# Will this change to a Trainium2 kernel pass its check?

The kernel runs 3 model parts in a row (qformer, siglip, santa) on the 8 cores of one Trainium2 chip. It is written with Tile and Bass and kept as a source tree under src/, which a build step joins into one file. The check builds it, runs it in the instruction-level simulator with the race detector on, and compares the outputs with a reference. The source before the change passes.

## The change

~~~diff
--- a/src/common/exchange.py
+++ b/src/common/exchange.py
@@ -31,6 +31,13 @@
             self.c.remote_dma(place(rank), given, remote_sem=self.sem[name], **self._to(arm, 0))
             if not rank:
                 self.c.wait_inc(self.sem[name], 4 * 16 + 4 * 8, acquire=[got])
+    def within_pair(self, name, got, given):
+        for arm in self.k.tc.SwitchCoreId([POOL], n=128):
+            rank = arm.logical % 8
+            e = rank % 2
+            for h in (1 - e, e):
+                self.c.remote_dma(got[:, e, :], given[h][:], remote_sem=self.sem[name], **self._to(arm, rank - e + h))
+        self.c.wait_inc(self.sem[name], 2 * 16, acquire=[got[:]])
     def on_first(self, engine):
         for arm in self.k.tc.SwitchCoreId([engine], n=128):
             if not arm.logical % 8:
--- a/src/common/norm.py
+++ b/src/common/norm.py
@@ -25,13 +25,12 @@
     if callable(x):
         near, total = view(norm.near, own), x
         dve.wait(*ready)
-        pe.wait(dve.did(total(near)))
+        ready = [dve.did(total(near))]
         x, a = total(None)
         dve.wait(dve.did(a))
-    else:
-        pe.wait(*ready)
     if fill:
         fill.pop(0)(s)
+    pe.wait(*ready)
     a = pe.did(chain(nc, mean, [(ones[:], near[:, j, :]) for j in [*range(own), *range(twice)]]))
     dve.wait(a)
     centered = dve.did(nc.vector.scalar_tensor_tensor(cen, over(mean, own), -1.0 / (128 * n), x, ALU.mult, ALU.add))
@@ -57,4 +56,6 @@
     dve.wait(a, g)
     for lo, hi in zip(cuts, cuts[1:]):
         emit(lo, hi, out[:, lo:hi, :], over(rstd, hi - lo))
+    if fill:
+        fill.pop(0)(s)
 
--- a/src/common/setup.py
+++ b/src/common/setup.py
@@ -35,6 +35,7 @@
         s.pool.settle()
         s.pool.did(nc.gpsimd.memset(k.stack4.raw[:], 0.0))
     k.act_pid = act.partition_id()
+    qformer_load.memory(k, p, k.stream)
     qformer_load.norm_vectors(k, k.stack2)
     more_vectors(k, "vectors2", act, k.stack2)
 def more_vectors(k, name, queue, stack, extra=()):
--- a/src/main.py
+++ b/src/main.py
@@ -2,7 +2,9 @@
 ALL = ("core_a", "core_b", "hbm")
 def input_shard_spec():
     cols, rows, vec = (None, ALL), (ALL, None), (ALL,)
-    spec = {"qformer_mem": rows, "qformer_w_up": cols, "qformer_b_up": vec, "qformer_w_down": rows}
+    spec = {"qformer_w_up": cols, "qformer_b_up": vec, "qformer_w_down": rows}
+    pairs = ("core_a", "core_b")
+    spec |= {"qformer_mem": ("hbm", None), "qformer_w_ck": (None, pairs), "qformer_w_cv": (None, pairs), "qformer_b_ck": (pairs,), "qformer_b_cv": (pairs,)}
     for n in ("q", "k", "v"):
         spec |= {"siglip_w_" + n: cols, "siglip_b_" + n: vec}
     past = (ALL, None, None, None)
--- a/src/qformer/cross_attention.py
+++ b/src/qformer/cross_attention.py
@@ -12,8 +12,8 @@
     a = s.pe.did(chain(k.nc, ps, [(p.w_cq[:, j, :], p.x[0].block(j)) for j in range(6)]))
     heads.queries(k, s, p, ps, a, lambda lo, hi: p.b_cq.col(0, lo, hi), 1)
 def run(k, s, p):
-    kT = p.kT[:].rearrange("p r c -> p (r c)")
+    kT, v = (t[:].rearrange("p e r -> p (e r)") for t in (p.kT, p.v))
     units = [(p.qz[:, u, :], kT, []) for u in range(3)]
-    a = attend(k, s, units, 8, (heads.whole(lambda t: p.v[:, t, :]), []), SCALE, CROSS, k.attn.views(3, 8), heads.finish(k, s, p))
+    a = attend(k, s, units, 8, (heads.whole(lambda t: v[:, 128 * t : 128 * t + 128]), []), SCALE, CROSS, k.attn.views(3, 8), heads.finish(k, s, p))
     s.hand(p.mix_give, a)
 
--- a/src/qformer/layer.py
+++ b/src/qformer/layer.py
@@ -12,33 +12,32 @@
         inputs.turn_x(k, s, p)
     with Section(k, "q_self") as s:
         work = self_attention.project(k, s, p)
-        self_attention.run(k, s, p, work, lambda s: memory.turn(k, s, p))
+        self_attention.run(k, s, p, work)
     k.x.scatter("mix0", p.mix_got[0][:], p.mix_give[:])
 def first_out(k, p):
     with Section(k, "q_keys") as s:
-        memory.keys_out(k, s, p, 0, memory.keys(k, s, p, 0, range(4)))
+        memory.turn(k, s, p)
         inputs.turn_own(k, s, p, 3, k.stack2.turn(k, s, 4))
+        memory.keys(k, s, p, 0, 4)
     with Section(k, "q_out0") as s:
         ps, a = project(k, s, lambda c: p.w_o[:, c, :], lambda c: p.mix_got[0][:, c, :], 8, 6, 0)
         marks = []
-        def rest(s):
-            memory.keys(k, s, p, 1, (0,), 9, 11)
-            marks.append(memory.keys(k, s, p, 1, (1, 2, 3)))
-        fill = [lambda s: memory.keys(k, s, p, 1, (0,), 0, 3), lambda s: memory.keys(k, s, p, 1, (0,), 3, 9), rest]
+        fill = [lambda s: memory.keys(k, s, p, 4, 6), lambda s: memory.keys(k, s, p, 6, 8)]
+        fill += [lambda s: marks.append(memory.keys(k, s, p, 8, 11)), lambda s: memory.keys_out(k, s, p, 1, marks[0])]
         residual.close(k, s, p, ps, (a,), ("q_g_a", "q_b_a", None), fill)
-        memory.keys_out(k, s, p, 1, marks[-1])
+        memory.keys_out(k, s, p, 0, marks[0])
     p.x[0].send(k)
-    k.x.scatter("k", p.kT[:], p.k_give[:])
+    k.x.within_pair("k", p.kT, p.k_give)
 def cross_queries(k, p):
     with Section(k, "q_cross_q") as s:
-        memory.values(k, s, p, 0)
-        memory.values(k, s, p, 1)
-        s.hand(p.v_give, (s.act, s.act.n))
+        memory.values(k, s, p)
+        for give in p.v_give:
+            s.hand(give, (s.act, s.act.n), (s.dve, s.dve.n))
         cross_attention.queries(k, s, p)
         s.dve.wait(k.stack3.turn(k, s, 4))
         s.dve.did(k.nc.vector.tensor_tensor(p.xb[:], p.xb[:], k.wide("q_b_co", 32), ALU.add))
         warm(k, 6)
-    k.x.scatter("v", p.v[:], p.v_give[:])
+    k.x.within_pair("v", p.v, p.v_give)
 def cross_half(k, p):
     with Section(k, "q_cross") as s:
         s.act.touch(k.attn.pT, k.attn.recip)
--- a/src/qformer/load.py
+++ b/src/qformer/load.py
@@ -1,5 +1,4 @@
 from concourse import bass
-from src.common.stream import RUN
 def own_columns(pid):
     return bass.ds(pid // 2 * 192 + pid % 2 * 64, 128)
 def blocks(k, name):
@@ -15,6 +14,8 @@
 def norm_vectors(k, stack):
     for n in ("b_o", "g_a", "b_a"):
         stack.add("q_" + n, k.ins["qformer_" + n][:], 6)
+    for h in range(2):
+        stack.add(f"q_b_ck{h}", k.ins["qformer_b_ck"][64 * h : 64 * h + 128], 1)
     stack.add("q_b_cq", k.ins["qformer_b_cq"][own_columns(k.act_pid)], 1)
     return stack.parts
 def later_vectors(k, stack):
@@ -25,21 +26,19 @@
     own = own_columns(k.pid)
     parts = [(t, t[:], blocks(k, n)[:, :, own]) for n, t in (("w_k", p.w_k), ("w_q", p.w_q), ("w_v", p.w_v))]
     return [*parts, (p.row_v, p.row_v[:], k.ins["qformer_b_v"][own].unsqueeze(0))]
-def half(k, st, name, pair, i, run=RUN):
-    st.load(pair[i], (pair[i][:], blocks(k, name)[:, :, 384 * i : 384 * i + 384]), run=run)
+def memory(k, p, st):
+    src = k.ins["qformer_mem"].rearrange("(t p) f -> p t f", p=128)
+    for t, cols in zip(p.mem_nat, (slice(0, 768), slice(768, 1408))):
+        st.load(t, (t[:], src[:, :, cols]), queue=k.nc.scalar)
 def first(k, p, st):
     x = k.ins["qformer_x"]
-    row = lambda name: k.ins["qformer_" + name][:].unsqueeze(0)
-    st.load(p.mem_nat, (p.mem_nat[:], k.ins["qformer_mem"][:, :]))
-    st.load(p.rows, (p.rows[:, 0:768], row("b_ck")), (p.rows[:, 768:1536], row("b_cv")))
-    half(k, st, "w_ck", p.w_ck, 0)
+    st.load(p.w_ck, (p.w_ck[:], blocks(k, "w_ck")))
     st.load(p.x_own, (p.x_own[0:12, :], x[bass.ds(k.pid * 12, 12), :]), (p.x_own[12:32, :], x[bass.ds(k.pid * 20 + 96, 20), :]))
     out_weights(k, "w_o", p.w_o, st)
-    half(k, st, "w_ck", p.w_ck, 1)
-    half(k, st, "w_cv", p.w_cv, 0, run=128)
 def cross(k, p, st):
+    st.load(p.w_cv, (p.w_cv[:], blocks(k, "w_cv")))
+    st.load(p.row_cv, (p.row_cv[:], k.ins["qformer_b_cv"][:].unsqueeze(0)))
     st.load(p.w_cq, (p.w_cq[:], blocks(k, "w_cq")[:, :, own_columns(k.pid)]))
-    half(k, st, "w_cv", p.w_cv, 1)
 def out_weights(k, name, t, st):
     src = k.ins["qformer_" + name].rearrange("(j r) c -> r j c", r=192)
     st.load(t, *[(t[:, e::2, :], src[64 * e : 64 * e + 128, :, :]) for e in range(2)])
--- a/src/qformer/memory.py
+++ b/src/qformer/memory.py
@@ -1,36 +1,53 @@
+from concourse import mybir
 from src.common.matmul import chain
 from src.common.turn import turn_blocks
-from src.common.warm import BANK
-from src.qformer.plan import MEMORY
-def starts(c):
-    return c // 2 * 192 + c % 2 * 64
+from src.qformer.plan import KEYS, TURN, VALUES
+ALU = mybir.AluOpType
+ACT = mybir.ActivationFunctionType
 def turn(k, s, p):
-    for bank, (lo, hi) in ((MEMORY[0], (0, 8)), (BANK, (8, 11))):
-        ps, ins = turn_blocks(k, [p.mem_nat[:, 128 * j : 128 * j + 128] for j in range(lo, hi)], bank, 128)
+    freed = []
+    for g, lo in enumerate(range(0, 11, 2)):
+        hi = min(lo + 2, 11)
+        nat, first = (p.mem_nat[0], 0) if hi <= 6 else (p.mem_nat[1], 6)
+        if g >= len(TURN):
+            s.pe.wait(freed[g - len(TURN)])
+        views = [nat[:, t, 128 * (j - first) : 128 * (j - first) + 128] for j in range(lo, hi) for t in range(4)]
+        ps, ins = turn_blocks(k, views, TURN[g % len(TURN)], 128)
         a = s.pe.did(ins)
-        s.dve.wait(a)
-        s.dve.did(k.nc.vector.tensor_copy(p.memT[:, lo:hi, :], ps))
-def keys(k, s, p, b, tiles, lo=0, hi=11):
-    nc, ps = k.nc, k.arena.bank(MEMORY[b])
-    for t in tiles:
-        at, here = starts(4 * b + t), ps[:, 128 * t : 128 * t + 128]
-        w, col = p.w_ck[at // 384], at % 384
-        ins = chain(nc, here, [(w[:, j, col : col + 128], p.memT[:, j, :]) for j in range(lo, hi)], start=lo == 0, stop=False)
-        if hi == 11:
-            ins = nc.tensor.matmul(here, lhsT=p.rows[:, at : 128 + at], rhs=k.consts.ones[0:1, :], start=False, stop=True)
+        line, copy = (s.dve, k.nc.vector.tensor_copy) if g % 2 else (s.act, k.nc.scalar.copy)
+        line.wait(a)
+        freed.append(line.did(copy(p.memT[:, lo:hi, :].rearrange("p j (t r) -> p (j t) r", r=128), ps)))
+    s.pe.wait(*freed[-2:])
+    for bank, mark in zip(TURN, [*freed[4:6], *freed[2:4]]):
+        s.hand(bank, mark)
+def keys(k, s, p, lo, hi):
+    for j in range(lo, hi):
+        for h in range(2):
+            ins = k.nc.tensor.matmul(k.arena.bank(KEYS[h]), lhsT=p.w_ck[:, j, 64 * h : 64 * h + 128], rhs=p.memT[:, j, :], start=j == 0, stop=j == 10)
     return s.pe.did(ins)
-def keys_out(k, s, p, b, ready):
-    s.act.wait(ready)
-    ps = k.arena.bank(MEMORY[b])
-    a = s.act.did(k.nc.scalar.copy(p.k_give[:, 4 * b : 4 * b + 4, :], ps.rearrange("p (s r) -> p s r", r=128)))
-    s.hand(MEMORY[b], a)
-def values(k, s, p, b):
+def keys_out(k, s, p, h, ready):
+    ps, bias, give = k.arena.bank(KEYS[h]), k.col(f"q_b_ck{h}"), p.k_give[h]
+    line = (s.act, s.dve)[h]
+    line.wait(ready)
+    if h:
+        a = line.did(k.nc.vector.tensor_scalar(give[:], ps, bias, None, ALU.add))
+    else:
+        a = line.did(k.nc.scalar.activation(give[:], ps, ACT.Identity, bias=bias))
+    s.hand(KEYS[h], a)
+    s.hand(give, a)
+def values(k, s, p):
     nc = k.nc
-    ps = k.arena.bank(MEMORY[b])[:, 0:384]
-    chain(nc, ps, [(p.memT[:, j, :], p.w_cv[b][:, j, :]) for j in range(11)], stop=False)
-    a = s.pe.did(nc.tensor.matmul(ps, lhsT=k.consts.ones[0:1, :], rhs=p.rows[:, 768 + 384 * b : 1152 + 384 * b], start=False, stop=True))
-    give = p.v_give[:].rearrange("p (j e) c -> p j e c", e=2)
-    s.act.wait(a)
-    for e in range(2):
-        s.act.did(nc.scalar.copy(give[:, 2 * b : 2 * b + 2, e, :], ps.rearrange("p (j c) -> p j c", c=192)[:, :, 64 * e : 64 * e + 128]))
+    for b, bank in enumerate(VALUES):
+        ps = k.arena.bank(bank)[:, 0:384].rearrange("p (t c) -> p t c", c=192)
+        for t in range(2):
+            at = 128 * (2 * b + t)
+            chain(nc, ps[:, t, :], [(p.memT[:, j, at : at + 128], p.w_cv[:, j, :]) for j in range(11)], stop=False)
+            ins = nc.tensor.matmul(ps[:, t, :], lhsT=k.consts.ones[0:1, :], rhs=p.row_cv[:], start=False, stop=True)
+        a = s.pe.did(ins)
+        line, copy = (s.dve, nc.vector.tensor_copy) if b else (s.act, nc.scalar.copy)
+        line.wait(a)
+        for h in range(2):
+            out = p.v_give[h][:, 256 * b : 256 * b + 256].rearrange("p (t c) -> p t c", c=128)
+            a = line.did(copy(out, ps[:, :, 64 * h : 64 * h + 128]))
+        s.hand(bank, a)
 
--- a/src/qformer/plan.py
+++ b/src/qformer/plan.py
@@ -4,35 +4,36 @@
 from src.common.halves import Gathered, Scattered
 SELF = Rings(rows=(0, 1), shifted=(2, 3), sums=(5,), outputs=(4,))
 CROSS = Rings(rows=(0, 1), shifted=(2, 3), sums=(5,), outputs=(4, 6))
-MEMORY = (6, 5)
+TURN = (6, 7, 0, 1)
+KEYS, VALUES = (6, 5), (0, 4)
 CUTS = (0, 3, 6)
 class Plan:
     def __init__(self, m):
         p = m.early.put
+        self.w_q, self.w_k, self.w_v, self.w_cq = (p(n, [128, 6, 128], BF) for n in ("w_q", "w_k", "w_v", "w_cq"))
         self.x_nat = [p("x_nat0", [96, 768], BF), p("x_nat1", [80, 768], BF), p("x_nat2", [80, 768], BF)]
         self.x_own = p("x_own", [32, 768], BF)
-        self.mem_nat = p("mem_nat", [128, 1408], BF)
-        self.w_ck, self.w_cv = ([p(f"{n}{half}", [128, 11, 384], BF) for half in (0, 1)] for n in ("w_ck", "w_cv"))
+        self.mem_nat = [p("mem_nat0", [128, 4, 768], BF), p("mem_nat1", [128, 4, 640], BF)]
+        self.w_ck, self.w_cv = (p(n, [128, 11, 192], BF) for n in ("w_ck", "w_cv"))
+        self.memT = p("memT", [128, 11, 512], BF)
         p = m.outs.put
         self.w_o, self.w_co = (p(n, [128, 8, 768], BF) for n in ("w_o", "w_co"))
         p = m.kept.put
         self.y0T = p("y0T", [128, 6, 32], BF)
         self.y0 = p("y0", [32, 768], BF)
         p = m.work.put
-        self.w_q, self.w_k, self.w_v, self.w_cq = (p(n, [128, 6, 128], BF) for n in ("w_q", "w_k", "w_v", "w_cq"))
         self.w_up = p("w_up", [128, 6, 384], BF)
         self.w_down = p("w_down", [128, 3, 768], BF)
         self.xT = p("xT", [128, 6, 256], BF)
-        self.memT = p("memT", [128, 11, 128], BF)
-        self.row_v, self.rows = p("q_row_v", [1, 128], BF), p("q_rows", [1, 768 * 2], BF)
+        self.row_v, self.row_cv = p("q_row_v", [1, 128], BF), p("q_row_cv", [1, 192], BF)
         self.masked_bias = p("masked_bias", [128, 2], F32)
         self.b_cq, self.b_up = Carried(p, "c_b_cq", 1), Carried(p, "c_b_up", 3)
         self.qz = p("qz", [128, 3, 128], BF)
-        self.kT = p("kT", [128, 8, 128], BF)
-        self.v = p("v", [128, 8, 128], BF)
+        self.kT = p("kT", [128, 2, 512], BF)
+        self.v = p("v", [128, 2, 4 * 128], BF)
         self.kT_self = p("kT_self", [128, 256], BF)
         self.v_self = p("v_self", [128, 2, 128], BF)
-        self.k_give, self.v_give = p("k_give", [128, 8, 128], BF), p("v_give", [128, 8, 128], BF)
+        self.k_give, self.v_give = ([p(f"{n}_give{h}", [128, 512], BF) for h in range(2)] for n in "kv")
         self.mix_give = p("mix_give", [128, 8, 32], BF)
         self.mix_got = [p(f"mix_got{n}", [128, 8, 32], BF) for n in (0, 1)]
         self.xb = p("xb", [128, 6, 32], F32)
--- a/src/qformer/self_attention.py
+++ b/src/qformer/self_attention.py
@@ -13,6 +13,7 @@
     m = pe.did(chain(nc, kps, [(p.w_k[:, j, :], p.xT[:, j, :]) for j in range(6)]))
     n = pe.did(chain(nc, qps, [(p.w_q[:, j, :], p.xT[:, j, :]) for j in range(6)]))
     turned = k.stack.turn(k, s, 6)
+    s.hand(6, turned)
     for line in (act, s.dve, s.pool):
         line.wait(turned)
     act.wait(m)
@@ -28,13 +29,12 @@
             act.wait(m)
             made.append(act.did(nc.scalar.copy(p.v_self[:], vps)))
     return keys, units, values, made
-def run(k, s, p, work, beside):
+def run(k, s, p, work):
     keys, units, values, made = work
     values(0)
     units = [(p.qz[:, u, :], p.kT_self[:], [keys, *units[u]]) for u in range(3)]
     groups = heads.whole(lambda t: p.v_self[:, t, :])
-    nothing = lambda s: None
-    fill = [nothing, lambda s: values(1), nothing, beside]
+    fill = [lambda s: None, lambda s: values(1)]
     a = attend(k, s, units, 2, (groups, made), SCALE, SELF, k.attn.views(3, 2), heads.finish(k, s, p), fill)
     s.hand(p.mix_give, a)
 
--- a/src/schedule.py
+++ b/src/schedule.py
@@ -24,7 +24,7 @@
 class Memory:
     def __init__(self, a):
         self.kept = a.region("kept", 25 * 1024)
-        self.early = a.region("early", 42752)
+        self.early = a.region("early", 43520)
         self.outs = a.region("outs", 24576)
         self.siglip = a.region("siglip", 29120)
         self.siglip_out = a.region("siglip_out", 20736)
@@ -38,7 +38,7 @@
         put = m.kept.put
         self.sems = {n: tc.alloc_semaphore("line_" + n) for n in ("pe", "act", "dve", "pool")}
         self.consts, self.norm, self.attn = Consts(self, put), Norm(put), Scratch(put)
-        self.stack, self.stack2, self.stack3, self.stack4 = (Stack(put, f"stack{i}", n) for i, n in enumerate((3, 19, 39, 100)))
+        self.stack, self.stack2, self.stack3, self.stack4 = (Stack(put, f"stack{i}", n) for i, n in enumerate((3, 21, 39, 100)))
         columns = Columns(self.stack, self.stack2, self.stack3, self.stack4)
         self.col, self.wide, self.cols, self.col16 = columns.col, columns.wide, columns.cols, columns.col16
         self.stream, self.warm = Stream(self), Warm(put, BF)
~~~

## Review

The diff adds two one-column parts to stack2 and grows its size from 19 to 21, makes memory loads on k.stream during setup, and moves several tiles between regions. This look, taken from the hunks of src/schedule.py, asks how regions are sized, and in which order setup, loads and the layer functions are called.

~~~text
$ cat -n src/schedule.py | sed -n '1,80p'
1	from src.common.arena import BF, Arena
2	from src.common.attend import Scratch
3	from src.common.consts import Consts
4	from src.common.exchange import SP, Exchanges
5	from src.common.lines import Section
6	from src.common.norm import Norm
7	from src.common.rows_out import natural, store
8	from src.common.setup import more_vectors, setup
9	from src.common.stream import Stream
10	from src.common.warm import Warm
11	from src.common.vectors import Columns, Stack
12	from src.qformer import layer as qformer
13	from src.qformer import load as qformer_load
14	from src.qformer.plan import Plan as QformerPlan
15	from src.santa import layer as santa
16	from src.santa import load as santa_load
17	from src.santa import residual as santa_residual
18	from src.santa.plan import Plan as SantaPlan
19	from src.siglip import layer as siglip
20	from src.siglip import load as siglip_load
21	from src.siglip import residual as siglip_residual
22	from src.siglip.pack import pack
23	from src.siglip.plan import Plan as SiglipPlan
24	class Memory:
25	    def __init__(self, a):
26	        self.kept = a.region("kept", 25 * 1024)
27	        self.early = a.region("early", 42752)
28	        self.outs = a.region("outs", 24576)
29	        self.siglip = a.region("siglip", 29120)
30	        self.siglip_out = a.region("siglip_out", 20736)
31	        self.work = a.region("work", 62 * 1024)
32	        self.last = self.work.again(36 * 1024)
33	class State:
34	    def __init__(self, tc, ins, outs):
35	        self.tc, self.nc, self.ins, self.outs = tc, tc.nc, ins, outs
36	        self.arena = Arena(self.nc)
37	        self.memory = m = Memory(self.arena)
38	        put = m.kept.put
39	        self.sems = {n: tc.alloc_semaphore("line_" + n) for n in ("pe", "act", "dve", "pool")}
40	        self.consts, self.norm, self.attn = Consts(self, put), Norm(put), Scratch(put)
41	        self.stack, self.stack2, self.stack3, self.stack4 = (Stack(put, f"stack{i}", n) for i, n in enumerate((3, 19, 39, 100)))
42	        columns = Columns(self.stack, self.stack2, self.stack3, self.stack4)
43	        self.col, self.wide, self.cols, self.col16 = columns.col, columns.wide, columns.cols, columns.col16
44	        self.stream, self.warm = Stream(self), Warm(put, BF)
45	        self.y0_all = self.nc.dram_tensor("y0_all", [8, 32, 768], BF)
46	        self.y1_all = self.nc.dram_tensor("y1_all", [8, 32, 1152], BF)
47	        self.v_rows = self.nc.dram_tensor("v_rows", [12, 128], BF)
48	        self.w_rest = self.nc.dram_tensor("w_rest", [128, 1152], BF)
49	def between(k, p, s):
50	    with Section(k, "q_end") as sec:
51	        a = qformer.close(k, sec, p)
52	        siglip_residual.enter(k, sec, s, p.y0T, a)
53	    s.x[0].send(k)
54	def last(k, s, t):
55	    with Section(k, "s_end") as sec:
56	        santa_residual.enter(k, sec, t, s.y1T, siglip.close(k, sec, s))
57	    t.h.send(k)
58	    k.x.scatter("t_res", t.res_got[:], t.res_give[:].rearrange("p (s f) -> p s f", s=8))
59	def run(tc, ins, outs):
60	    k = State(tc, ins, outs)
61	    m, st = k.memory, k.stream
62	    p, s, t = QformerPlan(m), SiglipPlan(m), SantaPlan(m)
63	    with tc.manual_schedule():
64	        halves = [*p.x, p.y, *s.x, s.y, t.h]
65	        names = ["k", "v", "mix0", "mix1", "y0", "s_mix", "y1", "t_res", "t_q", "t_mix", "t_y", *[n for h in halves for n in h.names()]]
66	        k.x = Exchanges(k, names, [*p.shared(), *s.shared(), *t.shared(), k.y0_all, k.y1_all])
67	        setup(k, p)
68	        qformer_load.first(k, p, st)
69	        qformer.self_half(k, p)
70	        st.after(p.mix_got[0])
71	        qformer_load.cross(k, p, st)
72	        qformer_load.later_vectors(k, k.stack3)
73	        more_vectors(k, "vectors3", k.nc.sync, k.stack3)
74	        qformer.first_out(k, p)
75	        extra = [*siglip_load.vectors(k, k.stack4), *santa_load.vectors(k, t, k.stack4)]
76	        more_vectors(k, "vectors4", k.nc.sync, k.stack4, extra)
77	        siglip_load.out_rest(k, st)
78	        qformer.cross_queries(k, p)
79	        st.after(p.v)
80	        qformer_load.late(k, p, st)
~~~

Line 41 gives stack2 the size 19 before the change, and line 67 runs setup before qformer_load.first of line 68. The regions' placement is in Arena. Stack is imported at line 11 from src/common/vectors.py; this look asks how rows are placed in a stack, what turn waits for, and where col, wide and cols look up a name.

~~~text
$ cat -n src/common/vectors.py | sed -n '1,80p'
1	from src.common.arena import BF, F32
2	class Stack:
3	    def __init__(self, put, name, rows, dtype=BF):
4	        self.rows, self.used, self.at, self.parts = rows, 0, {}, []
5	        self.raw = put(name + "_raw", [rows, 128], dtype)
6	        self.cols, self.cols16 = put(name + "_cols", [128, rows], F32), put(name + "_cols16", [128, rows], BF)
7	    def add(self, name, src, rows, width=128, start=0, spread=None):
8	        if name not in self.at:
9	            n = 4 if spread else rows
10	            self.at[name] = (self.used, n)
11	            self.used += n
12	        first, step = spread or (0, 1)
13	        r0 = self.at[name][0] + first
14	        assert self.used <= self.rows, name
15	        out = self.raw[r0 : r0 + step * (rows - 1) + 1 : step, start : start + width]
16	        self.parts.append((out, src.rearrange("(r w) -> r w", w=width)))
17	    def turn(self, k, s, bank):
18	        ps = k.arena.bank(bank, BF)[:, 0 : self.rows]
19	        a = s.pe.did(k.nc.tensor.transpose(ps, self.raw[:], k.consts.ident[0 : self.rows, 0 : self.rows]))
20	        s.dve.wait(a)
21	        s.dve.did(k.nc.vector.tensor_copy(self.cols16[:], ps))
22	        return s.dve.did(k.nc.vector.tensor_copy(self.cols[:], ps))
23	class Columns:
24	    def __init__(self, *stacks):
25	        self.stacks = stacks
26	    def find(self, name):
27	        return next((st.cols, *st.at[name]) for st in self.stacks if name in st.at)
28	    def cols(self, name, at, n):
29	        cols, c, _ = self.find(name)
30	        return cols[:, c + at : c + at + n]
31	    def col16(self, name, i):
32	        return next(st.cols16[:, st.at[name][0] + i : st.at[name][0] + i + 1] for st in self.stacks if name in st.at)
33	    def col(self, name, i=0, parts=128, start=0):
34	        cols, c, _ = self.find(name)
35	        return cols[start : start + parts, c + i : c + i + 1]
36	    def wide(self, name, width, lo=0, hi=None):
37	        cols, c, rows = self.find(name)
38	        hi = rows if hi is None else hi
39	        return cols[:, c + lo : c + hi].unsqueeze(2).broadcast_to([128, hi - lo, width])
~~~

Lines 17 to 22 of vectors.py transpose the whole raw tile into a PSUM bank and copy to cols16 and cols on DVE, so a reader of q_b_ck0 on ACT needs an order after that DVE copy. The new memory load passes queue=k.nc.scalar to stream.load in the diff. This look asks what load does with that argument, and how runs, slots and semaphore counts are set.

~~~text
$ cat -n src/common/stream.py | sed -n '1,80p'
1	SLOTS = 8
2	RUN = 768
3	def chunks(n, run=RUN):
4	    parts = -(-n // run)
5	    cuts = [n * i // parts for i in range(parts + 1)]
6	    return [slice(a, b) for a, b in zip(cuts, cuts[1:])]
7	class Stream:
8	    def __init__(self, k):
9	        self.k, self.turn, self.gate = k, 0, None
10	        self.ring = [k.tc.alloc_semaphore(f"ring{i}") for i in range(SLOTS)]
11	    def take(self):
12	        self.turn += 1
13	        return self.ring[(self.turn - 1) % SLOTS]
14	    def load(self, tensor, *parts, reads=(), run=RUN, queue=None):
15	        sem, queue = self.take(), queue or self.k.nc.sync
16	        gate, self.gate = self.gate, None
17	        tensors = [t[:] for t in (tensor, gate, *reads) if t is not None]
18	        pieces = [(v[..., c], x[..., c]) for v, x in parts for c in chunks(v.shape[-1], run)]
19	        with self.k.tc.tile_critical(name=f"load{self.turn}", done={(sem, 16 * len(pieces)): tensors}):
20	            if gate is not None:
21	                queue.keepalive_nop([queue.lower_ap(gate[:])])
22	            for view, source in pieces:
23	                queue.dma_start(out=view, in_=source).then_inc(sem, 16)
24	    def after(self, buffer):
25	        self.gate = buffer
~~~

The lines show that load honours queue, takes one of 8 ring semaphores per turn, and passes 16 per piece as the completion count. The diff adds qformer_load.memory in src/common/setup.py ahead of norm_vectors. This look asks where in setup that addition stands, which other ring turns precede it, and how vectors2 is brought in and on which queue.

~~~text
$ cat -n src/common/setup.py | sed -n '1,60p'
1	from src.common.lines import Section
2	from src.qformer import heads
3	from src.qformer import load as qformer_load
4	def setup(k, p):
5	    nc, c, act, sp, take = k.nc, k.consts, k.nc.scalar, k.nc.sync, k.stream.take
6	    eye, half = c.tables(nc)
7	    with Section(k, "tokens") as s:
8	        sem = take()
9	        act.dma_start(out=c.id32[:], in_=eye[:, :]).then_inc(sem, 16)
10	        s.counted(sem, 16, c.id32)
11	        a = s.dve.did(nc.vector.memset(c.ones[:], 1.0))
12	        b = s.dve.did(nc.vector.memset(k.warm.source[:], 1.0))
13	        s.hand(c.ones, a)
14	        s.hand(k.warm.source, b)
15	        nc.vector.wait_ge(sem, 16)
16	        s.dve.did(nc.vector.tensor_copy(c.ident[:], c.id32[:]))
17	        for t, (view, source) in zip(p.x_nat, qformer_load.tokens(k, p)):
18	            sem = take()
19	            act.dma_start(out=view, in_=source).then_inc(sem, 16)
20	            s.counted(sem, 16, t)
21	    with Section(k, "setup") as s:
22	        k.pid = sp.partition_id()
23	        for i, (t, view, source) in enumerate(qformer_load.own_weights(k, p)):
24	            sem = take()
25	            sp.dma_start(out=view, in_=source).then_inc(sem, 16)
26	            s.counted(sem, 16, t)
27	            if i == 1:
28	                sem = take()
29	                for view, source in qformer_load.own_vectors(k, p, k.stack, half):
30	                    sp.dma_start(out=view, in_=source).then_inc(sem, 16)
31	                s.counted(sem, 16 * len(k.stack.parts), k.stack.raw)
32	        act.preload_act_table_set("natural_log_exp_and_others")
33	        c.fill(k, s)
34	        heads.zeros(k, s, p)
35	        s.pool.settle()
36	        s.pool.did(nc.gpsimd.memset(k.stack4.raw[:], 0.0))
37	    k.act_pid = act.partition_id()
38	    qformer_load.norm_vectors(k, k.stack2)
39	    more_vectors(k, "vectors2", act, k.stack2)
40	def more_vectors(k, name, queue, stack, extra=()):
41	    parts, sem = [*stack.parts, *[x for _, *xs in extra for x in xs]], k.stream.take()
42	    with Section(k, name) as s:
43	        for view, source in parts:
44	            queue.dma_start(out=view, in_=source).then_inc(sem, 16)
45	        s.counted(sem, 16 * len(parts), stack.raw, *[t for t, *_ in extra])
~~~

The setup lines answer that memory now takes turns ahead of vectors2 on the ACT queue, the latter reading 21 rows. The hazards opened include: bytes in early past a limit or shared with later tiles, ring semaphore counts across two queues, PSUM banks 0, 1, 4 to 7, and within_pair counts. From the early region of src/schedule.py line 27: who places tiles there, and where are regions and banks defined?

~~~text
$ grep -rnE '\.early|\.siglip\b.*put|\.outs\b|\.again\(|def region|def again|def put|def bank|def counted|def hand|def wait|def did|def settle|def turn_blocks|fill\.pop|\.overlay|\.early\.' src
src/schedule.py:27:        self.early = a.region("early", 42752)
src/schedule.py:28:        self.outs = a.region("outs", 24576)
src/schedule.py:32:        self.last = self.work.again(36 * 1024)
src/schedule.py:35:        self.tc, self.nc, self.ins, self.outs = tc, tc.nc, ins, outs
src/schedule.py:123:            store(k, k.outs[0], k.y0_all)
src/schedule.py:124:            store(k, k.outs[1], k.y1_all)
src/common/turn.py:2:def turn_blocks(k, views, bank, rows):
src/common/norm.py:34:        fill.pop(0)(s)
src/common/norm.py:46:        fill.pop(0)(s)
src/common/norm.py:56:        fill.pop(0)(s)
src/common/arena.py:23:    def region(self, name, size):
src/common/arena.py:28:    def bank(self, i, dtype=F32):
src/common/arena.py:34:    def put(self, name, shape, dtype):
src/common/arena.py:38:    def again(self, offset=0):
src/common/lines.py:5:    def did(self, ins):
src/common/lines.py:9:    def wait(self, *marks):
src/common/lines.py:17:    def settle(self):
src/common/lines.py:27:    def hand(self, tensor, *marks):
src/common/lines.py:32:    def counted(self, sem, total, *tensors):
src/common/attend.py:10:    def banks(self):
src/common/attend.py:81:            fill.pop(0)(s)
src/qformer/plan.py:11:        p = m.early.put
src/qformer/plan.py:16:        p = m.outs.put
src/santa/plan.py:7:        p = m.early.again().put
src/santa/plan.py:12:        p = m.outs.again().put
src/siglip/plan.py:9:        p = m.siglip.put
src/siglip/plan.py:13:        p = m.early.again(24576).put
src/siglip/plan.py:21:        p = m.work.again().put
~~~

The grep shows that src/siglip/plan.py line 13 places tiles in early from byte 24576 and src/santa/plan.py line 7 from byte 0, where the change now puts w_ck, w_cv, memT and w_cq. Arena placement is defined in src/common/arena.py. This look asks which limits, padding and overlap rules arena.py sets for regions, again and bank.

~~~text
$ cat -n src/common/arena.py | sed -n '1,60p'
1	from concourse import mybir
2	BF = mybir.dt.bfloat16
3	F32 = mybir.dt.float32
4	SIZE = {BF: 2, F32: 4}
5	SLAB = 206 * 1024
6	class Arena:
7	    def __init__(self, nc):
8	        self.nc = nc
9	        self.base = (nc.sbuf_base + 31) // 32 * 32
10	        self.slab = nc.alloc_sbuf_tensor("slab", [128, SLAB], mybir.dt.uint8)
11	        self.top = 0
12	        self.psum = [nc.alloc_psum_tensor(f"bank{i}", [128, 512], F32) for i in range(8)]
13	        self.tensors = {t.name: t for t in self.psum}
14	    def at(self, name, shape, dtype, offset):
15	        n = SIZE[dtype]
16	        for s in shape[1:]:
17	            n *= s
18	        end = offset + (n + 31) // 32 * 32
19	        assert end <= SLAB, f"{name} ends at {end}, past the slab"
20	        t = self.nc.alloc_sbuf_tensor_at(name, list(shape), dtype, offset=self.base + offset)
21	        self.tensors[t.name] = t
22	        return t, end
23	    def region(self, name, size):
24	        r = Region(self, name, self.top, size)
25	        self.top += size
26	        assert self.top <= SLAB, f"{name} ends at {self.top}"
27	        return r
28	    def bank(self, i, dtype=F32):
29	        ap = self.psum[i][:]
30	        return ap if dtype == F32 else ap.bitcast(dtype)
31	class Region:
32	    def __init__(self, arena, name, start, size):
33	        self.arena, self.name, self.start, self.size, self.top = arena, name, start, size, start
34	    def put(self, name, shape, dtype):
35	        t, self.top = self.arena.at(name, shape, dtype, self.top)
36	        assert self.top <= self.start + self.size, f"{name} ends at {self.top - self.start} of {self.size} in {self.name}"
37	        return t
38	    def again(self, offset=0):
39	        return Region(self.arena, self.name, self.start + offset, self.size - offset)
~~~

The lines set a slab of 206 KiB, 32-byte padding and asserts, and again checks nothing about overlap. Further hazard: values now fills PSUM bank 4, and cross_queries later calls stack3.turn with bank 4, whose transpose has no written wait in vectors.py line 19. The diff calls s.hand(bank, a) there. This look asks whether hand and Section order PE after the DVE copies inside one section.

~~~text
$ cat -n src/common/lines.py | sed -n '1,75p'
1	import re
2	class Line:
3	    def __init__(self, engine, sem):
4	        self.engine, self.sem, self.n = engine, sem, 0
5	    def did(self, ins):
6	        ins.then_inc(self.sem, 1)
7	        self.n += 1
8	        return self, self.n
9	    def wait(self, *marks):
10	        for line, n in marks:
11	            self.engine.wait_ge(line.sem, n)
12	    def touch(self, *places):
13	        for place in places:
14	            first = [slice(0, 1)] * (len(place.shape) - 1) + [slice(0, 2)]
15	            self.did(self.engine.memzero(place[tuple(first)]))
16	        self.settle()
17	    def settle(self):
18	        if self.n:
19	            self.engine.wait_ge(self.sem, self.n)
20	class Section:
21	    def __init__(self, k, name):
22	        self.k, self.name, self.done, self.handed = k, name, {}, set()
23	        nc = k.nc
24	        engines = {"pe": nc.tensor, "act": nc.scalar, "dve": nc.vector, "pool": nc.gpsimd}
25	        self.pe, self.act, self.dve, self.pool = (Line(e, k.sems[n]) for n, e in engines.items())
26	        self.lines = self.pe, self.act, self.dve, self.pool
27	    def hand(self, tensor, *marks):
28	        tensor = self.k.arena.psum[tensor] if isinstance(tensor, int) else tensor
29	        for line, n in marks:
30	            self.done.setdefault((line.sem, n), []).append(tensor[:])
31	        self.handed.add(tensor.name)
32	    def counted(self, sem, total, *tensors):
33	        self.done[(sem, total)] = [t[:] for t in tensors]
34	        self.handed.update(t.name for t in tensors)
35	    def __enter__(self):
36	        self.guard = self.k.tc.tile_critical(name=self.name, done=self.done)
37	        self.guard.__enter__()
38	        return self
39	    def __exit__(self, kind, value, trace):
40	        if kind is None:
41	            tensors = self.k.arena.tensors
42	            for line in self.lines:
43	                if not line.n:
44	                    continue
45	                body = " ".join(str(i) for i in self.k.nc.cur_bb.bb.instructions if str(i.engine) == str(line.engine.engine))
46	                named = dict.fromkeys(re.findall(r"sym_ap\(([^)]*)\)", body))
47	                rest = [tensors[n][:] for n in named if n in tensors and n not in self.handed]
48	                self.done.setdefault((line.sem, line.n), []).extend(rest)
49	        return self.guard.__exit__(kind, value, trace)
~~~

The lines answer that hand fills the section's done table, adds the tensor's name to handed and puts no wait inside the section; a handed tile is also left out of the end-of-section mark. So hand gives bank 4 in cross_queries no PE wait between the DVE copies and stack3.turn. The diff calls cross_attention.queries between them; this look asks which waits PE takes there.

~~~text
$ cat -n src/qformer/cross_attention.py | sed -n '1,22p'
1	from src.common.attend import attend
2	from src.common.matmul import chain
3	from src.qformer import heads
4	from src.qformer.config import SCALE
5	from src.qformer.plan import CROSS
6	def queries(k, s, p):
7	    a = p.b_cq.make(k, s, lambda j, i: p.w_cq[:, j, :], 6, "q_b_a", [(0, 1, 128, "q_b_cq", 0)], 2)
8	    for line in (s.dve, s.act, s.pool):
9	        line.wait(a)
10	    s.act.wait(heads.mask_bias(k, s, p, p.b_cq.col(0), 1))
11	    ps = k.arena.bank(3)[:, 0:256]
12	    a = s.pe.did(chain(k.nc, ps, [(p.w_cq[:, j, :], p.x[0].block(j)) for j in range(6)]))
13	    heads.queries(k, s, p, ps, a, lambda lo, hi: p.b_cq.col(0, lo, hi), 1)
14	def run(k, s, p):
15	    kT = p.kT[:].rearrange("p r c -> p (r c)")
16	    units = [(p.qz[:, u, :], kT, []) for u in range(3)]
17	    a = attend(k, s, units, 8, (heads.whole(lambda t: p.v[:, t, :]), []), SCALE, CROSS, k.attn.views(3, 8), heads.finish(k, s, p))
18	    s.hand(p.mix_give, a)
~~~

Between values and stack3.turn, lines 7 to 13 show calls of b_cq.make and heads.queries, a chain on PE into bank 3, and waits on DVE, ACT and Pool but no written wait on PE. Whether make or heads.queries, called at lines 7 and 13, holds one stays open. This look asks where every pe.wait and each tensor-engine wait stands in src.

~~~text
$ grep -rnE 'pe\.wait|tensor\.wait|class Carried|def make|def queries|def mask_bias|for line in|\.turn\(k, s|BANK|pe\.settle|lines\b.*wait' src
src/common/norm.py:11:    def make(view):
src/common/norm.py:28:        pe.wait(dve.did(total(near)))
src/common/norm.py:32:        pe.wait(*ready)
src/common/norm.py:47:    pe.wait(a)
src/common/warm.py:1:BANK = 7
src/common/warm.py:7:        k.nc.tensor.matmul(k.arena.bank(BANK), lhsT=k.consts.ones[:], rhs=k.warm.source[:], start=True, stop=True)
src/common/lines.py:42:            for line in self.lines:
src/common/ffn.py:30:                    pe.wait(ready[m])
src/common/attend.py:4:from src.common.warm import BANK
src/common/attend.py:22:        pe.wait(*ready)
src/common/attend.py:26:                pe.wait(read[i - len(rings.rows)])
src/common/attend.py:39:        pe.wait(turned[u])
src/common/attend.py:43:                pe.wait(exped[i - len(rings.shifted)])
src/common/attend.py:55:            pe.wait(summed[u - len(rings.sums)])
src/common/attend.py:57:            pe.wait(freed[u - len(rings.outputs)])
src/common/attend.py:60:            pe.wait(exped[u * pieces + c])
src/common/attend.py:70:        pe.wait(*value_marks)
src/common/attend.py:89:            if bank != BANK:
src/common/carry.py:5:class Carried:
src/common/carry.py:8:    def make(self, k, s, w, nb, norm_bias, parts, bank):
src/qformer/self_attention.py:15:    turned = k.stack.turn(k, s, 6)
src/qformer/self_attention.py:16:    for line in (act, s.dve, s.pool):
src/qformer/layer.py:15:        self_attention.run(k, s, p, work, lambda s: memory.turn(k, s, p))
src/qformer/layer.py:20:        inputs.turn_own(k, s, p, 3, k.stack2.turn(k, s, 4))
src/qformer/layer.py:38:        s.dve.wait(k.stack3.turn(k, s, 4))
src/qformer/layer.py:60:        k.stack4.turn(k, s, 5)
src/qformer/memory.py:3:from src.common.warm import BANK
src/qformer/memory.py:8:    for bank, (lo, hi) in ((MEMORY[0], (0, 8)), (BANK, (8, 11))):
src/qformer/heads.py:4:def queries(k, s, p, ps, ready, bias, which):
src/qformer/heads.py:19:def mask_bias(k, s, p, bias, which):
src/qformer/cross_attention.py:6:def queries(k, s, p):
src/qformer/cross_attention.py:8:    for line in (s.dve, s.act, s.pool):
src/santa/layer.py:9:        keys.turn(k, s, p, (3, 4, 5, 6))
src/santa/layer.py:16:def queries_half(k, p):
src/santa/projections.py:18:def queries(k, s, p):
src/santa/attention.py:29:        pe.wait(turned[u])
src/santa/attention.py:41:    pe.wait(a)
src/siglip/rest.py:17:        s.pe.wait(a)
src/siglip/attention.py:28:    s.pe.wait(*ready)
~~~

The listing shows no pe.wait in src/common/carry.py, src/qformer/heads.py, memory.py or vectors.py, so the bank 4 hazard stays unguarded by such a name. Carried is in carry.py by line 5, and b_cq.make is called ahead of the stack3 transpose. This look asks whether make orders PE after DVE under another name.

~~~text
$ cat -n src/common/carry.py | sed -n '1,40p'
1	from concourse import mybir
2	from src.common.arena import F32
3	from src.common.matmul import chain
4	ALU = mybir.AluOpType
5	class Carried:
6	    def __init__(self, put, name, n):
7	        self.cols = put(name, [128, n], F32)
8	    def make(self, k, s, w, nb, norm_bias, parts, bank):
9	        ps = k.arena.bank(bank)
10	        for first, n, rows, _, _ in parts:
11	            for i in range(first, first + n):
12	                ins = chain(k.nc, ps[0:rows, i : i + 1], [(w(j, i), k.col16(norm_bias, j)) for j in range(nb)])
13	        a = s.pe.did(ins)
14	        s.dve.wait(a)
15	        for first, n, rows, name, at in parts:
16	            base = k.cols(name, at, n)[0:rows, :]
17	            a = s.dve.did(k.nc.vector.tensor_tensor(self.cols[0:rows, first : first + n], ps[0:rows, first : first + n], base, ALU.add))
18	        return a
19	    def col(self, i, lo=0, hi=128):
20	        return self.cols[lo:hi, i : i + 1]
~~~

Lines 10 to 18 of carry.py answer that make puts its waits on DVE and leaves PE free to run ahead. Also called between values and stack3.turn are heads.mask_bias and heads.queries, at lines 10 and 13 of cross_attention.py. This look asks whether either function makes PE wait for DVE, ACT or Pool before the bank 4 transpose.

~~~text
$ cat -n src/qformer/heads.py | sed -n '1,45p'
1	from concourse import mybir
2	ALU = mybir.AluOpType
3	ACT = mybir.ActivationFunctionType
4	def queries(k, s, p, ps, ready, bias, which):
5	    nc, act, dve, m = k.nc, s.act, s.dve, k.col("mask")
6	    low, up = slice(0, 64), slice(64, 128)
7	    dve.wait(ready)
8	    a = dve.did(nc.vector.tensor_scalar(p.qz[low, 0, :], ps[low, 0:128], bias(0, 64), None, ALU.add))
9	    act.wait(ready)
10	    b = act.did(nc.scalar.activation(p.qz[up, 1, :], ps[up, 128:256], ACT.Identity, bias=bias(64, 128)))
11	    c = dve.did(nc.vector.tensor_scalar(p.qz[low, 2, :], ps[low, 128:256], bias(0, 64), m[low, :], ALU.add, ALU.mult))
12	    masked = p.masked_bias[up, which : which + 1]
13	    d = act.did(nc.scalar.activation(p.qz[up, 2, :], ps[up, 0:128], ACT.Identity, bias=masked, scale=m[up, :]))
14	    return [a], [b], [c, d]
15	def zeros(k, s, p):
16	    for rows, u in ((slice(64, 128), 0), (slice(0, 64), 1)):
17	        s.pool.settle()
18	        s.pool.did(k.nc.gpsimd.memset(p.qz[rows, u, :], 0.0))
19	def mask_bias(k, s, p, bias, which):
20	    s.pool.settle()
21	    return s.pool.did(k.nc.gpsimd.tensor_tensor(p.masked_bias[:, which : which + 1], bias, k.col("mask"), ALU.mult))
22	def whole(value):
23	    return lambda u: [(slice(0, 128), slice(0, 128), value)]
24	def finish(k, s, p):
25	    nc, dve, m = k.nc, s.dve, k.col("mask")
26	    g = p.mix_give[:].rearrange("p s t -> p (s t)")
27	    def run(u, o, r, marks):
28	        dve.wait(*marks)
29	        if u < 2:
30	            rows = slice(64 * u, 64 * u + 64)
31	            return dve.did(nc.vector.tensor_tensor(g[rows, 128 * u : 128 * u + 128], o[rows, 0:128], r[rows, :], ALU.mult))
32	        for rows, cols in ((slice(0, 64), slice(128, 256)), (slice(64, 128), slice(0, 128))):
33	            a = dve.did(nc.vector.scalar_tensor_tensor(g[rows, cols], o[rows, 0:128], m[rows, :], r[rows, :], ALU.mult, ALU.mult))
34	        return a
35	    return run
~~~

Lines 4 to 14 and 19 to 21 of heads.py answer that neither function makes PE wait, so the bank 4 overwrite has no written order. The other hazard with a decisive single file is within_pair, which waits for 2 * 16 on a semaphore. This look asks what _to, the existing scatter and its wait count set in src/common/exchange.py.

~~~text
$ cat -n src/common/exchange.py | sed -n '1,60p'
1	from concourse import mybir
2	from concourse.replica_groups import get_cc_xor_peer_info
3	ALL = [list(range(8))]
4	POOL, SP = mybir.EngineType.Pool, mybir.EngineType.SP
5	class Exchanges:
6	    def __init__(self, k, names, shared):
7	        self.k = k
8	        self.manager = k.tc.collective(replica_groups=ALL, shared_outs=[t[:] for t in shared], sems=len(names))
9	        self.c = self.manager.__enter__()
10	        self.sem = dict(zip(names, self.c.sems))
11	    def _send(self, name, got, given, **pattern):
12	        inc = self.c.remote_dma_broadcast_einops(got, given, remote_sem=self.sem[name], **pattern)
13	        self.c.wait_inc(self.sem[name], inc, acquire=[got])
14	    def scatter_heads(self, name, got, given, rest):
15	        inc = self.c.remote_dma_broadcast_einops(got[:, 0:8, :], given[:], remote_sem=self.sem[name], rearrange="R p S f -> S p R f")
16	        for h in range(2):
17	            out, src = got[64 * h : 64 * h + 64, 8, :], rest[32 * h : 32 * h + 8, :, :]
18	            inc += self.c.remote_dma_broadcast_einops(out, src, remote_sem=self.sem[name], rearrange="R p S f -> S (R p) f")
19	        self.c.wait_inc(self.sem[name], inc, acquire=[got[:]])
20	    def gather(self, name, got, given):
21	        self._send(name, got, given, repeat="R p f -> S p R f")
22	    def _to(self, arm, rank):
23	        peer = get_cc_xor_peer_info(arm.logical, arm.logical % 8 ^ rank, node_id_4=arm.node_id_4)
24	        return dict(pid=peer.peer_pid, routing_id=peer.peer_routing_id, dma_engine_mask=peer.peer_dma_mask)
25	    def to_first(self, name, got, place, given, behind=None):
26	        gpsimd = self.k.nc.gpsimd
27	        if behind is not None:
28	            gpsimd.keepalive_nop([gpsimd.lower_ap(behind[:])])
29	        for arm in self.k.tc.SwitchCoreId([POOL], n=128):
30	            rank = arm.logical % 8
31	            self.c.remote_dma(place(rank), given, remote_sem=self.sem[name], **self._to(arm, 0))
32	            if not rank:
33	                self.c.wait_inc(self.sem[name], 4 * 16 + 4 * 8, acquire=[got])
34	    def on_first(self, engine):
35	        for arm in self.k.tc.SwitchCoreId([engine], n=128):
36	            if not arm.logical % 8:
37	                yield
38	    def scatter(self, name, got, given):
39	        self._send(name, got, given, rearrange="R p S f -> S p R f")
40	    def close(self):
41	        self.manager.__exit__(None, None, None)
~~~

The lines show that to_first waits for 4 * 16 + 4 * 8 over eight senders, so increments per sender differ; they do not show that self and pair partner give 16 each. That count, the early overlap with siglip and santa tiles, and ring slots stay open.

## Verdict

1. The change gives each core half of the memory rows, sends keys and values within a pair, moves tiles into early, and makes values use PSUM banks 0 and 4 instead of 6 and 5.
2. In cross_queries, values makes PE fill bank 4 and DVE copy it twice. Later in that section stack3.turn(k, s, 4) lets PE transpose into bank 4 (vectors.py 17-22). Before, the two used different banks.
3. Guard now: s.hand fills the section's done table and the set of handed names, and places no wait (lines.py 27-31). vectors.py 19 writes no wait. carry.py 13-18 waits on DVE, cross_attention.py 8-12 on DVE, ACT and Pool, heads.py 4-21 on DVE, ACT and Pool. The grep, on the source before the change, shows no pe.wait in those files or memory.py; the two that the diff adds to memory.py stand in its turn. PE can therefore transpose while DVE still reads bank 4: 39 bf16 columns lie inside the first values tile that DVE copies.
4. The hand mark for bank 4 also precedes the stack3 copies, and lines.py 47 omits handed tiles from the final mark.
5. Space: regions total 207040 bytes against 210944, from arena.py 5 and 26; that closes the slab limit.
6. Open: within_pair's 2 * 16, overlap in early with siglip and santa tiles, ring slots across two queues, and the bytes shifted in work. They weigh less.
7. The bank 4 overwrite weighs most and likely comes out as a data race.

Forecast: data race.

## The check

~~~text
tile_stack_qformer_siglip_santa.py: 45 modules, 1561 lines
E   concourse.bass_interp.WorkerRaceCondition: Worker process crashed during simulation: 1 (exit code 1), 3 (exit code 1), 6 (exit code 1), 7 (exit code 1), 8 (exit code 1)
E   Worker 1 raised bass_rust.PsumBankConflict: PSUM bank conflict (core 0): PE WRITE(bank4) and the earlier DVE READ(bank4) both use PSUM bank 4, partitions 0-31, and nothing orders them: the earlier instruction is DVE instruction #37 and engine PE is only synchronized with DVE instructions through #35. Two engines may not access one 2048-byte PSUM bank within the same 32-partition quadrant at the same time, reads included and whether or not their bytes overlap (here partitions 0-127 on DVE and 0-127 on PE): the bank is one single-ported RAM per partition and the hardware does not arbitrate. On trn2 the NEFF runs to completion and NRT reports TRAINIUM_NC_ERROR_TYPE_PSUM_COLLISION (NRT_EXEC_COMPLETED_WITH_ERR, code 1004), a colliding read can return corrupted data and a colliding Activation or DVE write is mostly dropped; measured for every pairing of a PE write, an Activation read or write and a DVE read or write in one block, clean across quadrants and across banks. Order the two with a semaphore wait, or put them on different banks. (neuron-cc's scheduler fences such pairs, in a p
E   Prior Instruction I-1055 : DVE TensorCopy out=[dt.bfloat16@timed_kernel/v_give1_153_set+256:[[512, 128], [1, 256]]] in=[dt.float32@bank4_set+64:[[512, 128], [192, 2], [1, 128]]]  update:S[line_dve]++1 layer=timed_kernel
E   Current Instruction I-1081 :  PE Matmult wait:S[ring2]>=144 out=[dt.bfloat16@bank4_set:[[1024, 128], [1, 39]]] in=[dt.bfloat16@timed_kernel/ident_95_set:[[128, 39], [1, 39]], dt.bfloat16@timed_kernel/stack2_raw_113_set:[[128, 39], [1, 128]]] start_tensor_calc=True stop_tensor_calc=True is_transpose=True tile_size=(64, 128) tile_position=(0, 0)  update:S[line_pe]++1 layer=timed_kernel
E   Prior READ AP: PhysicalAccessPattern(ap=[[512, 128], [192, 2], [1, 128]], offset=64, dtype=dt.float32, dynamic_ap_info=None, memref='bank4', memsetref='bank4_set', shape_register=None, bass_ap=None)
E   Current WRITE AP: PhysicalAccessPattern(ap=[[1024, 128], [1, 39]], offset=0, dtype=dt.bfloat16, dynamic_ap_info=None, memref='bank4', memsetref='bank4_set', shape_register=None, bass_ap=None)
E   Prior Instruction Traceback:
E     File "test_sim_stack_qformer_siglip_santa.py", line 1161, in test_tile_stack_qformer_siglip_santa
E       _rtest()
E     File "test_sim_stack_qformer_siglip_santa.py", line 867, in test_tile_stack_qformer_siglip_santa
E       _ret = tile_stack_qformer_siglip_santa_kernel(tc, ins, outs)
E     File "src/main.py:14, in tile_stack_qformer_siglip_santa_kernel
E       schedule__run(tc, ins, outs)
E     File "src/schedule.py:78, in schedule__run
E       qformer_layer__cross_queries(k, p)
E     File "src/qformer/layer.py:33, in qformer_layer__cross_queries
E       qformer_memory__values(k, s, p)
E     File "src/qformer/memory.py:51, in qformer_memory__values
E       a = line.did(copy(out, ps[:, :, 64 * h : 64 * h + 128]))
E   Current Instruction Traceback:
E     File "test_sim_stack_qformer_siglip_santa.py", line 1161, in test_tile_stack_qformer_siglip_santa
E       _rtest()
E     File "test_sim_stack_qformer_siglip_santa.py", line 867, in test_tile_stack_qformer_siglip_santa
E       _ret = tile_stack_qformer_siglip_santa_kernel(tc, ins, outs)
E     File "src/main.py:14, in tile_stack_qformer_siglip_santa_kernel
E       schedule__run(tc, ins, outs)
E     File "src/schedule.py:78, in schedule__run
E       qformer_layer__cross_queries(k, p)
E     File "src/qformer/layer.py:37, in qformer_layer__cross_queries
E       s.dve.wait(k.stack3.turn(k, s, 4))
E     File "src/common/vectors.py:19, in turn
E       a = s.pe.did(k.nc.tensor.transpose(ps, self.raw[:], k.consts.ident[0 : self.rows, 0 : self.rows]))
E   (The other workers' errors are in this exception's `raised`, and on stderr.)
1 failed
~~~

## Finding the cause

The run answers that bank 4 decides it: PE instruction I-1081 from vectors.py line 19 met DVE read I-1055 from memory.py line 51 with no order. Bank 4 is handed to stack3.turn at src/qformer/layer.py line 37, named in the traceback. This look asks how first_out, cross_queries and the sections after them use banks.

~~~text
$ cat -n src/qformer/layer.py | sed -n '1,70p'
1	from concourse import mybir
2	from src.common.ffn import down, up
3	from src.common.lines import Section
4	from src.common.out_proj import project
5	from src.common.warm import warm
6	from src.qformer import cross_attention, inputs, memory, residual, self_attention
7	from src.qformer.config import FF_BLOCKS
8	ALU = mybir.AluOpType
9	def self_half(k, p):
10	    with Section(k, "q_in") as s:
11	        warm(k, 5)
12	        inputs.turn_x(k, s, p)
13	    with Section(k, "q_self") as s:
14	        work = self_attention.project(k, s, p)
15	        self_attention.run(k, s, p, work)
16	    k.x.scatter("mix0", p.mix_got[0][:], p.mix_give[:])
17	def first_out(k, p):
18	    with Section(k, "q_keys") as s:
19	        memory.turn(k, s, p)
20	        inputs.turn_own(k, s, p, 3, k.stack2.turn(k, s, 4))
21	        memory.keys(k, s, p, 0, 4)
22	    with Section(k, "q_out0") as s:
23	        ps, a = project(k, s, lambda c: p.w_o[:, c, :], lambda c: p.mix_got[0][:, c, :], 8, 6, 0)
24	        marks = []
25	        fill = [lambda s: memory.keys(k, s, p, 4, 6), lambda s: memory.keys(k, s, p, 6, 8)]
26	        fill += [lambda s: marks.append(memory.keys(k, s, p, 8, 11)), lambda s: memory.keys_out(k, s, p, 1, marks[0])]
27	        residual.close(k, s, p, ps, (a,), ("q_g_a", "q_b_a", None), fill)
28	        memory.keys_out(k, s, p, 0, marks[0])
29	    p.x[0].send(k)
30	    k.x.within_pair("k", p.kT, p.k_give)
31	def cross_queries(k, p):
32	    with Section(k, "q_cross_q") as s:
33	        memory.values(k, s, p)
34	        for give in p.v_give:
35	            s.hand(give, (s.act, s.act.n), (s.dve, s.dve.n))
36	        cross_attention.queries(k, s, p)
37	        s.dve.wait(k.stack3.turn(k, s, 4))
38	        s.dve.did(k.nc.vector.tensor_tensor(p.xb[:], p.xb[:], k.wide("q_b_co", 32), ALU.add))
39	        warm(k, 6)
40	    k.x.within_pair("v", p.v, p.v_give)
41	def cross_half(k, p):
42	    with Section(k, "q_cross") as s:
43	        s.act.touch(k.attn.pT, k.attn.recip)
44	        s.dve.touch(k.attn.diag, k.attn.maxes, p.mix_give)
45	        cross_attention.run(k, s, p)
46	        warm(k, 12)
47	    k.x.scatter("mix1", p.mix_got[1][:], p.mix_give[:])
48	def second_out(k, p):
49	    with Section(k, "q_out1") as s:
50	        ps, a = project(k, s, lambda c: p.w_co[:, c, :], lambda c: p.mix_got[1][:, c, :], 8, 6, 0)
51	        residual.close(k, s, p, ps, (a,), ("q_g_c", "q_b_c", "q_b_down"), [lambda s: warm(k, 2), lambda s: warm(k, 3)])
52	        p.b_up.make(k, s, lambda j, m: p.w_up[:, j, 128 * m : 128 * m + 128], 6, "q_b_c", [(0, 3, 128, "q_b_up", 0)], 3)
53	        warm(k, 18)
54	        k.nc.scalar.preload_act_table_set("gelu_apprx_tanh_and_others")
55	    p.x[1].send(k)
56	def ffn(k, p):
57	    with Section(k, "q_ffn") as s:
58	        marks = up(k, s, p.w_up, p.x[1], FF_BLOCKS, p.b_up.col, p.hid, (0, 1, 2))
59	        k.stack4.turn(k, s, 5)
60	        down(k, s, p.w_down, p.hid, marks, p.y, 0, FF_BLOCKS, (3, 4))
61	    p.y.send(k, 0)
62	    with Section(k, "q_down") as s:
63	        down(k, s, p.w_down, p.hid, [], p.y, 1, FF_BLOCKS, (6,))
64	        k.nc.scalar.preload_act_table_set("natural_log_exp_and_others")
65	        warm(k, 16)
66	    p.y.send(k, 1)
67	def close(k, s, p):
68	    s.dve.touch(k.norm.near, p.r, p.y0T)
69	    ps, a = p.y.fold(k, s, 0)
70	    fill = [lambda s: warm(k, 2), lambda s: warm(k, 3), lambda s: warm(k, 4)]
~~~

The traceback answers that src/qformer/layer.py line 37 places the transpose in bank 4; for a move, a bank that no reader in that section holds is sought. This look, from the arena.bank calls in memory.py and cross_attention.py, asks which banks the kernel names and where, so that a free bank can be chosen.

~~~text
$ grep -rnE '\.bank\(|make\(k, s|rows=\(|^[A-Z, ]+ = .*\([0-9]|psum\[|bank=|warm\(k' src
src/common/turn.py:5:    ps = k.arena.bank(bank, BF)[:, 0 : n * rows].rearrange("p (j r) -> p j r", r=rows)
src/common/turn.py:12:    ps = k.arena.bank(bank, BF)[0:cols, 0 : 128 * n]
src/common/norm.py:23:    mean, var = (k.arena.bank(b)[:, 0:width] for b in (bank, bank + 1))
src/common/halves.py:31:        ps = k.arena.bank(bank)[:, 0 : 32 * self.cuts[-1]]
src/common/warm.py:5:def warm(k, n):
src/common/warm.py:7:        k.nc.tensor.matmul(k.arena.bank(BANK), lhsT=k.consts.ones[:], rhs=k.warm.source[:], start=True, stop=True)
src/common/arena.py:29:        ap = self.psum[i][:]
src/common/lines.py:28:        tensor = self.k.arena.psum[tensor] if isinstance(tensor, int) else tensor
src/common/vectors.py:18:        ps = k.arena.bank(bank, BF)[:, 0 : self.rows]
src/common/ffn.py:7:    ps = [k.arena.bank(banks[m])[0:n, 0:256] for m, n in enumerate(blocks)]
src/common/ffn.py:26:        ps = k.arena.bank(banks[turn])[:, 0 : 256 * n]
src/common/out_proj.py:5:    ps = k.arena.bank(bank)[:, 0 : nb * 32].rearrange("p (j t) -> p j t", t=32)
src/common/exchange.py:3:ALL = [list(range(8))]
src/common/attend.py:27:            ps = k.arena.bank(rings.rows[i % len(rings.rows)])[:, 0 : 128 * each]
src/common/attend.py:44:            ps = k.arena.bank(rings.shifted[i % len(rings.shifted)])[:, 0 : 128 * each]
src/common/attend.py:58:        total = k.arena.bank(rings.sums[u % len(rings.sums)])[:, 0:128]
src/common/attend.py:71:        o = k.arena.bank(rings.outputs[u % len(rings.outputs)])
src/common/carry.py:9:        ps = k.arena.bank(bank)
src/qformer/self_attention.py:11:    kps, qps = a.bank(3)[:, 0:256], a.bank(4)[:, 0:256]
src/qformer/self_attention.py:12:    vps = a.bank(5)[:, 0:256].rearrange("p (t c) -> p t c", c=128)
src/qformer/layer.py:11:        warm(k, 5)
src/qformer/layer.py:39:        warm(k, 6)
src/qformer/layer.py:46:        warm(k, 12)
src/qformer/layer.py:51:        residual.close(k, s, p, ps, (a,), ("q_g_c", "q_b_c", "q_b_down"), [lambda s: warm(k, 2), lambda s: warm(k, 3)])
src/qformer/layer.py:52:        p.b_up.make(k, s, lambda j, m: p.w_up[:, j, 128 * m : 128 * m + 128], 6, "q_b_c", [(0, 3, 128, "q_b_up", 0)], 3)
src/qformer/layer.py:53:        warm(k, 18)
src/qformer/layer.py:65:        warm(k, 16)
src/qformer/layer.py:70:    fill = [lambda s: warm(k, 2), lambda s: warm(k, 3), lambda s: warm(k, 4)]
src/qformer/plan.py:5:SELF = Rings(rows=(0, 1), shifted=(2, 3), sums=(5,), outputs=(4,))
src/qformer/plan.py:6:CROSS = Rings(rows=(0, 1), shifted=(2, 3), sums=(5,), outputs=(4, 6))
src/qformer/plan.py:7:TURN = (6, 7, 0, 1)
src/qformer/plan.py:8:KEYS, VALUES = (6, 5), (0, 4)
src/qformer/plan.py:9:CUTS = (0, 3, 6)
src/qformer/memory.py:26:            ins = k.nc.tensor.matmul(k.arena.bank(KEYS[h]), lhsT=p.w_ck[:, j, 64 * h : 64 * h + 128], rhs=p.memT[:, j, :], start=j == 0, stop=j == 10)
src/qformer/memory.py:29:    ps, bias, give = k.arena.bank(KEYS[h]), k.col(f"q_b_ck{h}"), p.k_give[h]
src/qformer/memory.py:41:        ps = k.arena.bank(bank)[:, 0:384].rearrange("p (t c) -> p t c", c=192)
src/qformer/cross_attention.py:7:    a = p.b_cq.make(k, s, lambda j, i: p.w_cq[:, j, :], 6, "q_b_a", [(0, 1, 128, "q_b_cq", 0)], 2)
src/qformer/cross_attention.py:11:    ps = k.arena.bank(3)[:, 0:256]
src/santa/layer.py:27:        warm(k, 14)
src/santa/layer.py:33:        ps = k.arena.bank(0)[:, 0:256]
(67 lines in all)
~~~

The section of lines 31 to 39 of layer.py uses banks 0 and 4 through VALUES, 2 and 3 in cross_attention.py, and warm's bank 7; bank 5 is not among them. keys_out hands bank 5 in q_out0, where residual.close runs. This look asks which banks residual.close passes on, so that bank 5 is known to be clear.

~~~text
$ grep -rnE 'def |norm|bank|turn|fill|fold|touch' src/qformer/residual.py
2:from src.common.norm import layer_norm, total
6:def close(k, s, p, ps, ready, names, fill=(), end=False):
10:    def emit(lo, hi, scaled, rstd):
19:    layer_norm(k, s, total(k, ps, p.xb, p.r), ready, 6, 0, 32, EPS, lambda lo, hi: wide(gain, 32, lo, hi), 1, cuts, emit, fill)
21:        return dve, dve.n
23:    rstd = k.norm.rstd[:].unsqueeze(1).broadcast_to([128, 6, 32])
24:    dve.did(nc.vector.tensor_tensor(p.xb[:], view(k.norm.out), rstd, ALU.mult))
~~~

Line 19 of residual.py answers only in part: it gives layer_norm the literal 1 in the place that likely holds the bank, and norm.py line 23 uses that bank and the next, so bank 5 is likely outside. The patch asks whether moving the stack3 transpose to bank 5 clears the conflict and the rest of the run.

The message names PE Matmult I-1081 writing bank 4 (vectors.py line 19, called from layer.py line 37) against DVE TensorCopy I-1055 reading bank 4 (memory.py line 51): PE is synchronized with DVE through #35 and the read is #37. The change set VALUES = (0, 4) in src/qformer/plan.py line 8, so values fills bank 4 and DVE copies it, while stack3.turn kept bank 4 in the same section. The hand call in values waits for nothing inside the section, and make, mask_bias and heads.queries put no wait on PE. Banks 0, 4, 2, 3 and 7 are in use there; bank 5 was last read by keys_out in q_out0, and its hand mark covers that read.

~~~diff
--- a/src/qformer/layer.py
+++ b/src/qformer/layer.py
@@ -34,7 +34,7 @@
         for give in p.v_give:
             s.hand(give, (s.act, s.act.n), (s.dve, s.dve.n))
         cross_attention.queries(k, s, p)
-        s.dve.wait(k.stack3.turn(k, s, 4))
+        s.dve.wait(k.stack3.turn(k, s, 5))
         s.dve.did(k.nc.vector.tensor_tensor(p.xb[:], p.xb[:], k.wide("q_b_co", 32), ALU.add))
         warm(k, 6)
     k.x.within_pair("v", p.v, p.v_give)
~~~

The bank 4 conflict should be gone, since the stack3 transpose and its DVE copies then use bank 5, which is ordered after keys_out by its hand mark and before the sums of q_cross by the section's final mark. The check likely passes; an early-region overlap or a within_pair count could still show.

~~~text
tile_stack_qformer_siglip_santa.py: 45 modules, 1561 lines
Relative error of output 0 in the simulator: 3.476e-03
Relative error of output 1 in the simulator: 4.519e-03
Relative error of output 2 in the simulator: 5.263e-03
1 passed
~~~

## Why

The change moves values in src/qformer/memory.py to PSUM banks 0 and 4 (VALUES in src/qformer/plan.py) and has DVE copy bank 4 into v_give. Later in the section q_cross_q, stack3.turn, called from src/qformer/layer.py line 37, has PE transpose the raw tile of stack3 (stack2_raw in the message) into bank 4. The s.hand call in values puts no wait on PE. The first run raised PsumBankConflict: PE was synchronized with DVE through #35, while the bank 4 read was #37. With the transpose moved to bank 5 and nothing else altered, the check passed.

In q_cross_q, the stack3 transpose, with no PE wait written in Stack.turn, held in bank 4 while values used banks 6 and 5, failed there once values used bank 4, and held in bank 5 with values in 0 and 4.

Read before the verdict: src/schedule.py:1-80, src/common/vectors.py:1-80, src/common/stream.py:1-80, src/common/setup.py:1-60, src/common/arena.py:1-60, src/common/lines.py:1-75, src/qformer/cross_attention.py:1-22, src/common/carry.py:1-40, src/qformer/heads.py:1-45, src/common/exchange.py:1-60.
